# Will this change to a Trainium2 kernel pass its check?

The kernel runs 4 model parts in a row (lintf, samvit, mingru, tinystar) on the 8 cores of one Trainium2 chip. It is written with Tile and Bass and kept as a source tree under src/, which a build step joins into one file. The check builds it, runs it in the instruction-level simulator with the race detector on, and compares the outputs with a reference. The source before the change passes.

## The change

~~~diff
--- a/src/mingru/mlp.py
+++ b/src/mingru/mlp.py
@@ -14,15 +14,15 @@
 def early(p):
     t = p.t
     chain(p, residual(p), [(t("m.order"), t("m.y1")[:, 0:512]), bias_row(p, t("m.rows"), 0, ALL, C.ROWS)], p.bank[RESIDUAL].free, part="first")
-def onto(p, n, mark, bank, free=None):
-    src, dst = p.bank[bank].ap[:, 0 : 4 * C.ROWS].rearrange("p (k r) -> p k r", k=4), p.t("m.yT")[:, n, :, :]
+def onto(p, mark, bank):
+    src, dst = p.bank[bank].ap[:, 0 : 4 * C.ROWS].rearrange("p (k r) -> p k r", k=4), p.t("m.yT")
     m = p.bank[bank].free = p.dve.after(mark).tensor_copy(dst, src)
     outs = [residual(p)[:, j * 128 : j * 128 + 128] for j in range(4)]
-    return add_rows(p, outs, dst, [m, free])
+    return add_rows(p, outs, dst, m)
 def stage(p, trail):
     t, rows = p.t, C.ROWS
     steps = [(r, t("m.gT")[:, r, :]) for r in range(8)]
-    x1 = onto(p, 0, turned_product(p, p.bank[2], t("m.wo"), steps, rows, 4, trail.there), 2)
+    x1 = onto(p, turned_product(p, p.bank[2], t("m.wo"), steps, rows, 4, trail.there), 2)
     spin(p, 1, 6)
     root = t("root")[:, 0:1]
     m = mean_square(p, residual(p), t("m.xn2"), t("root")[:, 1:2], root, C.EPS, x1)
@@ -40,7 +40,7 @@
                 view = lambda bank: bank.ap[:, 0 : 4 * rows].rearrange("p (n r) -> p n r", n=4)
                 g = p.act.after(m).activation(t("m.sg")[:, 4 * c : 4 * c + 4, :], view(p.bank[gb]), FN.Silu)
         hid.append(p.dve.after(m, g).tensor_tensor(t("m.hid")[:, 4 * c : 4 * c + 4, :], view(p.bank[ub]), t("m.sg")[:, 4 * c : 4 * c + 4, :], ALU.mult))
-    steps = [(j, t("m.hid")[:, j, :], hid[j // 4], p.stream.mark("m.down")) for j in range(12)]
-    m = onto(p, 1, turned_product(p, p.bank[0], t("m.down"), steps, rows, 4), 0, xn)
+    steps = [(t("m.hid")[:, j, :], t("m.down")[:, j, :], hid[j // 4], p.stream.mark("m.down")) for j in range(12)]
+    m = chain(p, residual(p), steps, xn, part="next")
     return p.dve.after(m).tensor_copy(t("m.y2"), residual(p))
 
--- a/src/mingru/plan.py
+++ b/src/mingru/plan.py
@@ -43,7 +43,7 @@
         ("m.sg", (128, 12, 40), F32),
         ("m.hid", (128, 12, 40), BF16),
         ("m.y2", (40, 512), BF16),
-        ("m.yT", (128, 2, 4, 40), BF16),
+        ("m.yT", (128, 4, 40), BF16),
     ]),
 ]
 
--- a/src/schedule.py
+++ b/src/schedule.py
@@ -70,10 +70,10 @@
             p.stream.through("m.gate", after=halves.here)
         with p.section("mingru"):
             p.act.engine.preload_act_table(FN.Silu)
-            ahead(p)
             piece = m_windows.stage(p, None)
             pieces = exchange.gather(p, "pieces", t("m.pieces"), t("m.piece").rearrange("p k r -> p (k r)"), piece)
             p.stream.through("m.up", after=pieces.here)
+            ahead(p)
             t_keys.turn(p, range(0, 12), (4, 5, 6, 7), t_keys.double(p))
             warm.spin(p, 1, 7)
             g = m_scan.stage(p, pieces)
~~~

## Review

The change alters m.down's use in src/mingru/mlp.py, the shape of m.yT in src/mingru/plan.py and the place of ahead(p) in src/schedule.py. What does mlp.py hold in full, and which helpers and banks does it use?

~~~text
$ cat -n src/mingru/mlp.py | sed -n '1,60p'
1	from src.common.isa import ALU, FN
2	from src.common.mm import bias_row, chain
3	from src.common.norm import mean_square
4	from src.common.turn import bf16, turn
5	from src.common.thin import add_rows, turned_product
6	from src.common.vectors import FOUR
7	from src.common.warm import spin
8	from src.mingru import config as C
9	ALL = slice(0, 512)
10	RESIDUAL = 7
11	RING = ((1, 2), (3, 4), (5, 6))
12	def residual(p):
13	    return p.bank[RESIDUAL].ap[: C.ROWS, :]
14	def early(p):
15	    t = p.t
16	    chain(p, residual(p), [(t("m.order"), t("m.y1")[:, 0:512]), bias_row(p, t("m.rows"), 0, ALL, C.ROWS)], p.bank[RESIDUAL].free, part="first")
17	def onto(p, n, mark, bank, free=None):
18	    src, dst = p.bank[bank].ap[:, 0 : 4 * C.ROWS].rearrange("p (k r) -> p k r", k=4), p.t("m.yT")[:, n, :, :]
19	    m = p.bank[bank].free = p.dve.after(mark).tensor_copy(dst, src)
20	    outs = [residual(p)[:, j * 128 : j * 128 + 128] for j in range(4)]
21	    return add_rows(p, outs, dst, [m, free])
22	def stage(p, trail):
23	    t, rows = p.t, C.ROWS
24	    steps = [(r, t("m.gT")[:, r, :]) for r in range(8)]
25	    x1 = onto(p, 0, turned_product(p, p.bank[2], t("m.wo"), steps, rows, 4, trail.there), 2)
26	    spin(p, 1, 6)
27	    root = t("root")[:, 0:1]
28	    m = mean_square(p, residual(p), t("m.xn2"), t("root")[:, 1:2], root, C.EPS, x1)
29	    xn = p.dve.after(m).scalar_tensor_tensor(t("m.xn2"), residual(p), root[:rows, :], t("m.gm"), ALU.mult, ALU.mult)
30	    (m,) = turn(p, t("m.xn2"), (0,), (FOUR,), xn)
31	    h2 = p.dve.after(m).tensor_copy(t("m.h2T"), bf16(p.bank[0])[:, 0 : 4 * rows].rearrange("p (k r) -> p k r", k=4))
32	    p.stream.through("t.wv", after=h2)
33	    hid = []
34	    for c, (gb, ub) in enumerate(RING):
35	        for b, w in ((gb, t("m.gate")), (ub, t("m.up"))):
36	            for n in range(4):
37	                j = 4 * c + n
38	                m = chain(p, p.bank[b].ap[:, n * rows : n * rows + rows], [(w[:, k, j * 128 : j * 128 + 128], t("m.h2T")[:, k, :]) for k in range(4)], [h2, p.stream.mark("m.gate", "m.up"), p.bank[b].free])
39	            if b == gb:
40	                view = lambda bank: bank.ap[:, 0 : 4 * rows].rearrange("p (n r) -> p n r", n=4)
41	                g = p.act.after(m).activation(t("m.sg")[:, 4 * c : 4 * c + 4, :], view(p.bank[gb]), FN.Silu)
42	        hid.append(p.dve.after(m, g).tensor_tensor(t("m.hid")[:, 4 * c : 4 * c + 4, :], view(p.bank[ub]), t("m.sg")[:, 4 * c : 4 * c + 4, :], ALU.mult))
43	    steps = [(j, t("m.hid")[:, j, :], hid[j // 4], p.stream.mark("m.down")) for j in range(12)]
44	    m = onto(p, 1, turned_product(p, p.bank[0], t("m.down"), steps, rows, 4), 0, xn)
45	    return p.dve.after(m).tensor_copy(t("m.y2"), residual(p))
~~~

The change moves ahead(p) in src/schedule.py after the through call for m.up. What is ahead, and what order of stream calls and stages surrounds it?

~~~text
$ cat -n src/schedule.py | sed -n '1,80p'
1	from contextlib import ExitStack
2	from src.common import consts, exchange, outputs, slots, warm
3	from src.common.isa import ALU, FN
4	from src.common.program import Program
5	from src.lintf import attend as l_attend
6	from src.lintf import loads as l_loads
7	from src.lintf import mix as l_mix
8	from src.lintf import mlp as l_mlp
9	from src.lintf import plan as l_plan
10	from src.mingru import loads as m_loads
11	from src.mingru import mlp as m_mlp
12	from src.mingru import plan as m_plan
13	from src.mingru import scan as m_scan
14	from src.mingru import windows as m_windows
15	from src.samvit import attend as s_attend
16	from src.samvit import loads as s_loads
17	from src.samvit import mlp as s_mlp
18	from src.samvit import plan as s_plan
19	from src.samvit import scores as s_scores
20	from src.tinystar import attend as t_attend
21	from src.tinystar import keys as t_keys
22	from src.tinystar import loads as t_loads
23	from src.tinystar import mlp as t_mlp
24	from src.tinystar import plan as t_plan
25	from src.tinystar import query as t_query
26	from src.tinystar import total as t_total
27	PLAN = [*consts.PLAN, *slots.PLAN, *l_plan.PLAN, *s_plan.PLAN, *m_plan.PLAN, *t_plan.PLAN]
28	def fill(p, core):
29	    first, second = s_loads.batches(p, core)
30	    m_own, m_late = m_loads.batches(p)
31	    vec, kn, vn, t_first, t_late = t_loads.batches(p, core)
32	    for batches in (first, second, m_own[1:], [kn], m_own[:1], [vec], m_late, t_first, [vn], t_late):
33	        p.stream.add(batches)
34	def ahead(p):
35	    m_scan.ahead(p)
36	    t_query.ahead(p)
37	    p.dve.tensor_scalar(p.t("t.eighth"), p.t("t.rows")[0:2, :], 0.125, None, ALU.mult)
38	def run(tc, ins, outs):
39	    with ExitStack() as stack, tc.manual_schedule():
40	        p = Program(tc, ins, outs, PLAN, stack)
41	        t, nc = p.t, p.nc
42	        p.stream.add(l_loads.batches(p))
43	        side = nc.vector.snap(nc.vector.partition_id() // 4)
44	        p.gathered = slots.gathered(p)
45	        with p.section("lintf"):
46	            p.stream.through("l.rows2")
47	            core = nc.sync.partition_id()
48	            fill(p, core)
49	            consts.make(p)
50	            nc.gpsimd.remote_dma_hostgen_rebase()
51	            k, mine = l_attend.stage(p)
52	            states = exchange.gather(p, "states", t("l.states"), t("l.mine").rearrange("p j f -> p (j f)"), mine)
53	            p.stream.through("s.rows", after=states.here)
54	            y = l_mlp.stage(p, l_mix.stage(p, k, states))
55	            warm.spin(p, 0, 10)
56	            rows = exchange.swap(p, "rows", t("l.pair")[:, 0, :], t("l.pair")[:, 1, :], y)
57	            p.stream.through("s.far", after=rows.here)
58	        with p.section("samvit"):
59	            s_attend.ahead(p)
60	            s_attend.prepare(p)
61	            qk, v = s_attend.stage(p, side)
62	            m_windows.prepare(p)
63	            mT = s_scores.stage(p, qk, v)
64	            heads = exchange.swap(p, "heads", t("s.other"), t("s.mT").rearrange("p j r -> p (j r)"), mT)
65	            p.stream.through("s.down1", after=heads.here)
66	            s_mlp.early(p, mT)
67	            part = s_mlp.stage(p, heads)
68	            exchange.to_first(p, "y0", [(p.gathered["y0"], t("l.pair")[:, 1, :])], None)
69	            halves = exchange.scatter(p, "halves", t("s.halves"), t("s.part"), part, "R (m S j) c -> S (R m j) c", m=4, j=4)
70	            p.stream.through("m.gate", after=halves.here)
71	        with p.section("mingru"):
72	            p.act.engine.preload_act_table(FN.Silu)
73	            ahead(p)
74	            piece = m_windows.stage(p, None)
75	            pieces = exchange.gather(p, "pieces", t("m.pieces"), t("m.piece").rearrange("p k r -> p (k r)"), piece)
76	            p.stream.through("m.up", after=pieces.here)
77	            t_keys.turn(p, range(0, 12), (4, 5, 6, 7), t_keys.double(p))
78	            warm.spin(p, 1, 7)
79	            g = m_scan.stage(p, pieces)
80	            trail = exchange.scatter(p, "trail", t("m.gT"), t("m.g"), g)
~~~

mlp.py lines 43 to 45 show that m.down fed turned_product into bank 0 before and goes straight into residual(p) now; schedule.py lines 34 to 37 show that ahead contains m_scan.ahead, t_query.ahead and one vector instruction. How does chain read its steps, waits and part in src/common/mm.py?

~~~text
$ cat -n src/common/mm.py | sed -n '1,60p'
1	def chain(p, out, steps, ready=None, part=None):
2	    for i, (a, b, *marks) in enumerate(steps):
3	        last = i == len(steps) - 1
4	        lane = p.pe.after(ready, marks)
5	        m = (lane if last else lane.quiet).matmul(out, a, b, start=part != "next" and i == 0, stop=last, skip_group_check=part is not None)
6	    return m
7	def rows_by(xT, w, cols):
8	    return [(xT[:, k, :], w[:, k, cols]) for k in range(xT.shape[1])]
9	def cols_by(xT, w, cols):
10	    return [(w[:, k, cols], xT[:, k, :]) for k in range(xT.shape[1])]
11	def bias_row(p, stack, i, cols, rows):
12	    n = i + 1
13	    return (p.t("ident")[:n, i : i + 1].to_broadcast([n, rows]), stack[:n, cols])
14	def bias_col(p, stack, i, cols, rows):
15	    n = i + 1
16	    return (stack[:n, cols], p.t("ident")[:n, i : i + 1].to_broadcast([n, rows]))
~~~

mm.py lines 2 to 6 show that part "next" keeps start false on each step and that each step waits for ready and for its marks. schedule.py line 35 shows that m_scan.ahead runs first inside ahead. Which instructions does m_scan.ahead issue, on which engines and tiles, and what does m_scan.stage take from it?

~~~text
$ cat -n src/mingru/scan.py | sed -n '1,70p'
1	from src.common.isa import ALU, FN
2	from src.common.mm import chain
3	from src.common.vectors import columns
4	from src.mingru import config as C
5	def ahead(p):
6	    t = p.t
7	    m = columns(p, t("m.cols")[:, 0:2], [(t("m.vec"), [slice(0, 128)])], 2, p.stream.mark("m.vec"), p.act)
8	    p.pool.after(m).tensor_scalar(t("m.cols")[:, 2:3], t("m.cols")[:, 1:2], C.SHIFT, 0.5, ALU.add, ALU.mult)
9	def stage(p, pieces):
10	    t, cols = p.t, p.t("m.cols")
11	    f, u, y = (p.bank[b].ap[:, 0 : C.LENGTH] for b in (4, 5, 6))
12	    x = t("m.pieces").rearrange("p r (k m j) -> p k m r j", k=4, j=4)
13	    over = lambda w: [(w[:, k, :], x[:, k, 0:10, :, :]) for k in range(4)]
14	    mf, mu, my = chain(p, f, over(t("m.wf")), [pieces.there, p.stream.mark("m.wf", "m.wu", "m.wy"), [p.bank[b].free for b in (4, 5, 6)]]), chain(p, u, over(t("m.wu"))), chain(p, y, over(t("m.wy")))
15	    th, keep, feed, trail, side = (t("m." + n) for n in ("th", "keep", "feed", "trail", "side"))
16	    a = p.act.after(mf).activation(th, f, FN.Tanh, bias=cols[:, 2:3], scale=0.5)
17	    k = p.dve.after(a).tensor_scalar(keep, th, 0.5, 0.5, ALU.mult, ALU.add)
18	    b = p.pool.after(a).tensor_scalar(feed, th, -0.5, 0.5, ALU.mult, ALU.add)
19	    d = p.dve.after(mu, b).scalar_tensor_tensor(feed, u, cols[:, 0:1], feed, ALU.add, ALU.mult)
20	    s = p.act.after(my).activation(side, y, FN.Silu)
21	    d = p.dve.after(k, d).tensor_tensor_scan(trail, keep, feed, 0.0, ALU.mult, ALU.add)
22	    split = lambda x, first, n: x[:, first : first + 8 * n].rearrange("p (m s j) -> p s m j", s=8, j=4)
23	    for c, (dst, first, n) in enumerate(((slice(0, C.CRIT), 8 * C.REST, C.CRIT), (slice(C.CRIT, C.ROWS), 0, C.REST))):
24	        out = t("m.g")[:, :, dst].rearrange("p s (m j) -> p s m j", j=4)
25	        m = p.dve.after(d, s).tensor_tensor(out, split(trail, first, n), split(side, first, n), ALU.mult)
26	    return m
~~~

schedule.py line 74 shows that m_windows.stage ran after ahead and comes before it under the change. Which tiles and banks does m_windows use, and does it read anything that ahead writes?

~~~text
$ cat -n src/mingru/windows.py | sed -n '1,70p'
1	from src.common.isa import ALU, FN
2	from src.common.mm import chain
3	from src.common.turn import bf16, turn
4	from src.common.vectors import FOUR
5	from src.mingru import config as C
6	N = C.OWN
7	def prepare(p):
8	    t, ident = p.t, p.t("ident")
9	    p.pool.tensor_tensor(t("m.fold"), ident[:, 0:64], ident[:, 64:128], ALU.add)
10	    p.pool.tensor_copy(t("m.order")[:, 0 : C.CRIT], ident[:N, C.REST : C.ROWS])
11	    p.pool.tensor_copy(t("m.order")[:, C.CRIT : C.ROWS], ident[:N, 0 : C.REST])
12	def stage(p, halves):
13	    t, fold, src = p.t, p.t("m.fold"), p.t("s.halves")
14	    low, twin, high = p.bank[0], p.bank[1], p.bank[2]
15	    a = chain(p, low.ap[:N, :], [(fold, src[:, 0:512])], [halves, low.free])
16	    b = chain(p, twin.ap[:N, :], [(fold, src[:, 0:512])], twin.free)
17	    c = chain(p, high.ap[:N, 0:256], [(fold, src[:, 512:768])], high.free)
18	    y = p.dve.after(a).tensor_copy(t("m.y1")[:, 0:512], low.ap[:N, :])
19	    total, root = t("m.total")[:, 0:1], t("m.total")[:, 1:2]
20	    s = p.act.after(b).activation(t("m.junk"), twin.ap[:N, :], FN.Square, accum_out=total)
21	    s = p.dve.after(s).tensor_scalar(root, total, 1.0 / C.WIDTH, C.EPS, ALU.mult, ALU.add)
22	    s = p.pool.after(s).tensor_tensor(root, root, t("half")[:N, :], ALU.pow)
23	    xn = p.dve.after(y, s).scalar_tensor_tensor(t("m.xn"), t("m.y1")[:, 0:512], root, t("m.ga"), ALU.mult, ALU.mult)
24	    c = p.act.after(c).copy(t("m.y1")[:, 512:768], high.ap[:N, 0:256])
25	    (m,) = turn(p, t("m.xn"), (3,), (FOUR,), xn)
26	    turned = bf16(p.bank[3])[:, 0 : 4 * N].rearrange("p (k r) -> p k r", k=4)
27	    piece = p.dve.after(m).tensor_copy(t("m.piece"), turned[:, :, 0 : C.SENT])
28	    low.free, twin.free, high.free, p.bank[3].free = y, s, c, piece
29	    return piece
~~~

windows.py lines 12 to 29 show banks 0 to 3 written and their free marks set at line 28, with no read of m.cols. Two possible hazards are the residual overwritten before xn and the bank of columns. Which banks and waits does columns use?

~~~text
$ cat -n src/common/vectors.py | sed -n '1,60p'
1	from src.common.isa import BF16
2	def every(step, k, start=0):
3	    return slice(start + k, start + 128 * step, step)
4	FOUR = [every(4, k) for k in range(4)]
5	SIX = [every(6, k) for k in range(6)]
6	JOINED = FOUR + [every(2, k, 512) for k in range(2)]
7	REPEATED = FOUR + [every(2, k) for k in range(2)]
8	def tiled(src, joined=False):
9	    if joined:
10	        return [src[0:512, :].rearrange("(p k) n -> p k n", k=4), src[512:768, :].rearrange("(p k) n -> p k n", k=2)]
11	    return src.rearrange("(p k) n -> p k n", p=128)
12	def pieces(tile, src, first, last, step):
13	    return [(tile[:, k : k + step, :], src[:, k : k + step, :]) for k in range(first, last, step)]
14	def wide_loads(vectors, stack):
15	    return [(stack[i : i + 1, : v.shape[0]], v.rearrange("(a n) -> a n", a=1)) for i, v in enumerate(vectors)]
16	def tall_loads(vectors, stack):
17	    loads, at = [], 0
18	    for v in vectors:
19	        n = v.shape[0] // 128
20	        loads.append((stack[at : at + n, :], v.rearrange("(a n) -> a n", n=128)))
21	        at += n
22	    assert at == stack.shape[0]
23	    return loads
24	def columns(p, cols, parts, bank, ready, lane):
25	    dst = p.bank[bank].ap.bitcast(BF16)
26	    at, todo = 0, [(stack, s) for stack, slices in parts for s in slices]
27	    for i, (stack, s) in enumerate(todo):
28	        rows = stack.shape[0]
29	        step = rows + rows % 2
30	        lane_ = p.pe.after(ready, p.ident_ready, p.bank[bank].free)
31	        m = (lane_ if i == len(todo) - 1 else lane_.quiet).transpose(dst[:, at : at + rows], stack[:, s], p.t("ident")[:rows, :rows])
32	        at += step
33	    src = dst[:, 0:at]
34	    out = lane.after(m).copy(cols[:, 0:at], src) if lane is p.act else lane.after(m).tensor_copy(cols[:, 0:at], src)
35	    p.bank[bank].free = out
36	    return out
~~~

vectors.py lines 30 to 35 show columns waiting for bank.free and setting it anew, with bank 2 chosen in scan.py. How does src/common/program.py define lanes, marks and banks?

~~~text
$ cat -n src/common/program.py | sed -n '1,80p'
1	from contextlib import contextmanager
2	from src.common.arena import Arena
3	from src.common.lanes import EPOCH, Lane
4	from src.common.stream import Stream
5	class Bank:
6	    def __init__(self, ap):
7	        self.ap, self.free = ap, None
8	class Program:
9	    def __init__(self, tc, ins, outs, plan, stack):
10	        self.tc, self.nc = tc, tc.nc
11	        nc = tc.nc
12	        self.ins = {k: v[tuple(slice(None) for _ in v.shape)] for k, v in ins.items()}
13	        self.outs = [v[:, :] for v in outs]
14	        engines = dict(pe=nc.tensor, act=nc.scalar, dve=nc.vector, pool=nc.gpsimd)
15	        self.lanes = {k: Lane(k, e, tc.alloc_semaphore("lane_" + k)) for k, e in engines.items()}
16	        self.pe, self.act, self.dve, self.pool = (self.lanes[k] for k in engines)
17	        self.arena = Arena(tc, plan, stack)
18	        self.pairs = self.arena.pairs
19	        self.bank = [Bank(self.pairs[i // 2][:, i % 2, :]) for i in range(8)]
20	        self.stream = Stream(self)
21	        self.entered = False
22	    def t(self, name):
23	        return self.arena.ap(name)
24	    @contextmanager
25	    def section(self, name):
26	        done = {}
27	        EPOCH[0] += 1
28	        with self.tc.tile_critical(name=name, done=done):
29	            for lane in self.lanes.values():
30	                lane.begin()
31	            for bank in self.bank:
32	                bank.free = None
33	            self.stream.begin()
34	            self.finished, self.foreign = {}, []
35	            yield
36	            self.stream.finish(done)
37	            for sem, count, ap in self.foreign:
38	                done.setdefault((sem, count), []).append(whole(ap))
39	            for lane in self.lanes.values():
40	                assert lane.covered, f"{name}: the last instructions of {lane.name} raise nothing"
41	                if lane.count:
42	                    late = [whole(a) for n, a in lane.touched.items() if n not in self.finished]
43	                    done.setdefault((lane.sem, lane.count), []).extend(late)
44	            for tensor, mark in self.finished.values():
45	                done.setdefault((mark.sem, mark.count), []).append(tensor)
46	    def finish(self, ap, mark):
47	        self.finished[ap.tensor.name] = (whole(ap), mark)
48	def whole(ap):
49	    t = ap.tensor
50	    return t[tuple(slice(None) for _ in t.shape)]
~~~

program.py lines 26 to 45 show bank free marks reset to None per section and an assertion that each lane's last instructions raise a count. How do src/common/lanes.py lanes count, wait and mark coverage?

~~~text
$ cat -n src/common/lanes.py | sed -n '1,38p'
1	EPOCH = [0]
2	class Mark:
3	    def __init__(self, sem, count):
4	        self.sem, self.count, self.epoch = sem, count, EPOCH[0]
5	class Quiet:
6	    def __init__(self, lane):
7	        self.lane = lane
8	    def __getattr__(self, op):
9	        return lambda *args, **how: self.lane.issue(op, False, args, how)
10	class Lane:
11	    def __init__(self, name, engine, sem):
12	        self.name, self.engine, self.sem = name, engine, sem
13	        self.quiet = Quiet(self)
14	        self.begin()
15	    def begin(self):
16	        self.count, self.covered, self.seen, self.touched = 0, True, {}, {}
17	    def after(self, *marks):
18	        for m in marks:
19	            if isinstance(m, (list, tuple)):
20	                self.after(*m)
21	            elif m is not None and m.epoch == EPOCH[0] and self.seen.get(id(m.sem), 0) < m.count:
22	                self.engine.wait_ge(m.sem, m.count)
23	                self.seen[id(m.sem)] = m.count
24	        return self
25	    def issue(self, op, marked, args, how):
26	        for a in (*args, *how.values()):
27	            tensor = getattr(a, "tensor", None)
28	            if tensor is not None and tensor.name not in self.touched:
29	                self.touched[tensor.name] = a
30	        inst = getattr(self.engine, op)(*args, **how)
31	        self.covered = marked
32	        if not marked:
33	            return None
34	        inst.then_inc(self.sem, 1)
35	        self.count += 1
36	        return Mark(self.sem, self.count)
37	    def __getattr__(self, op):
38	        return lambda *args, **how: self.issue(op, True, args, how)
~~~

lanes.py lines 17 to 24 show that after skips marks of an older section. schedule.py lines 75 to 77 show the pieces gather and the m.up loads ahead of ahead's new place. How does src/common/exchange.py wait, and on which engines?

~~~text
$ cat -n src/common/exchange.py | sed -n '1,59p'
1	from concourse.libnrt import CoreAddress, get_dma_mask_from_physical, logical_to_physical_core_id
2	from concourse.replica_groups import get_cc_xor_peer_info
3	from src.common.isa import GROUP
4	from src.common.lanes import Mark
5	CORES_PER_NODE = 128
6	TO_FIRST = 4 * 16 + 4 * 8
7	class Sent:
8	    def __init__(self, here, there):
9	        self.here, self.there = here, there
10	def _semaphores(p, name):
11	    return [p.tc.alloc_semaphore(f"{name}_{end}", fresh=True) for end in ("in", "out")]
12	def _track(p, arrived, n, dst, sent, m, src):
13	    p.foreign += [(arrived, n, dst), (sent, m, src)]
14	    return Sent(Mark(sent, m), Mark(arrived, n))
15	def flat(marks):
16	    if isinstance(marks, (list, tuple)):
17	        return [m for part in marks for m in flat(part)]
18	    return [] if marks is None else [marks]
19	def _broadcast(p, name, dst, src, ready, **how):
20	    arrived, sent = _semaphores(p, name)
21	    pool, last = p.nc.gpsimd, flat(ready)
22	    p.pool.after(last[:-1])
23	    if not p.entered:
24	        how["bir_kernel_barrier"], p.entered = GROUP, True
25	    trigger = pool.remote_dma_broadcast_einops(dst, src, remote_sem=arrived, local_sem=sent, **how)
26	    if last:
27	        trigger.wait_op(last[-1].sem, last[-1].count, "sem-ge")
28	    return _track(p, arrived, trigger.ins.remote_sem_inc(), dst, sent, pool.remote_dma_broadcast_local_sem_inc, src)
29	def gather(p, name, every, mine, ready):
30	    return _broadcast(p, name, every, mine, ready, repeat="R p f -> S p R f")
31	def scatter(p, name, out, mine, ready, pattern="R p S f -> S p R f", **sizes):
32	    return _broadcast(p, name, out, mine, ready, rearrange=pattern, sizes=sizes or None)
33	def swap(p, name, theirs, mine, ready):
34	    arrived, sent = _semaphores(p, name)
35	    pool = p.nc.gpsimd
36	    for arm in pool.switch_core_id(n=CORES_PER_NODE):
37	        peer = get_cc_xor_peer_info(arm.logical, 4)
38	        pool.wait_ge(ready.sem, ready.count)
39	        pool.remote_dma(theirs, mine, remote_sem=arrived, local_sem=sent, pid=peer.peer_pid, routing_id=peer.peer_routing_id, dma_engine_mask=peer.peer_dma_mask)
40	    n = bin(peer.peer_dma_mask).count("1")
41	    return _track(p, arrived, n, theirs, sent, n, mine)
42	def to_first(p, name, pieces, ready):
43	    arrived, sent = _semaphores(p, name)
44	    pool = p.nc.gpsimd
45	    for arm in pool.switch_core_id(n=CORES_PER_NODE):
46	        rank = arm.logical % 8
47	        here, there = (logical_to_physical_core_id(k) for k in (arm.logical, arm.logical - rank))
48	        first, mask = CoreAddress.from_physical(there), get_dma_mask_from_physical(here, there)
49	        for m in flat(ready):
50	            pool.wait_ge(m.sem, m.count)
51	        for gathered, mine in pieces:
52	            pool.remote_dma(gathered[:, rank, :], mine, remote_sem=arrived, local_sem=sent, pid=first.pnc, routing_id=first.rid, dma_engine_mask=mask)
53	        own = len(pieces) * bin(mask).count("1")
54	        if rank:
55	            pool.nop().then_inc(arrived, len(pieces) * TO_FIRST)
56	        if own < len(pieces) * 16:
57	            pool.nop().then_inc(sent, len(pieces) * 16 - own)
58	    for gathered, mine in pieces:
59	        p.foreign += [(arrived, len(pieces) * TO_FIRST, gathered), (sent, len(pieces) * 16, mine)]
~~~

schedule.py line 77 shows t_keys.turn over banks 4 to 7 right after the new place of ahead. Which engines, tiles and waits does src/tinystar/keys.py use?

~~~text
$ cat -n src/tinystar/keys.py | sed -n '1,15p'
1	from src.common.turn import bf16
2	def turn(p, seqs, banks, ready=None):
3	    t = p.t
4	    for n, b in enumerate(seqs):
5	        bank = p.bank[banks[n % len(banks)]]
6	        dst = bf16(bank)[:, 0:384]
7	        for i in range(3):
8	            lane = p.pe.after(ready, bank.free)
9	            src = t("t.kn")[:, b, 2 * i : 2 * i + 2, :].rearrange("p j e -> p (j e)")
10	            m = (lane if i == 2 else lane.quiet).transpose(dst[:, i * 128 : i * 128 + 128], src, t("ident"))
11	        out = t("t.kT")[:, b, :, :].rearrange("p i n -> p (i n)")
12	        bank.free = p.dve.after(m).tensor_copy(out, dst) if n % 2 else p.act.after(m).copy(out, dst)
13	def double(p):
14	    t = p.t
15	    return p.dve.tensor_copy(t("t.kn")[64:128, :, 5, :], t("t.kn")[0:64, :, 5, :])
~~~

keys.py lines 8 to 15 show pe, act and dve marks for t_keys.turn and no pool mark. At scan.py line 16 act reads cols[:, 2:3] after mf alone, though line 8 writes it on pool. Does src/common/warm.py spin wait for anything on pool?

~~~text
$ cat -n src/common/warm.py | sed -n '1,8p'
1	def spin(p, bank, count, after=None):
2	    ident = p.t("ident")
3	    wide = ident.rearrange("p (a n) -> p a n", a=1).to_broadcast([128, 4, 128])
4	    out = p.bank[bank].ap.rearrange("p (a n) -> p a n", a=4)
5	    for i in range(count):
6	        lane = p.pe.after(after, p.bank[bank].free)
7	        m = (lane if i == count - 1 else lane.quiet).matmul(out, ident, wide, start=True, stop=True)
8	    return m
~~~

warm.py line 6 shows spin on bank 1 waiting for twin.free, which windows.py line 28 sets to s, a pool mark now earlier than ahead. Does mean_square in src/common/norm.py finish each read of the residual bank before the mark that xn waits for?

~~~text
$ cat -n src/common/norm.py | sed -n '1,23p'
1	from src.common.isa import ALU, FN
2	def statistics(p, x, chunks, stat, mean, root, eps, ready):
3	    dve, rows = p.dve, x.shape[0]
4	    for i, c in enumerate(chunks):
5	        m = dve.after(ready).bn_stats(stat[:rows, i, :], x[:, c])
6	    m = dve.after(m).bn_aggr(mean[:rows, :], stat[:rows, : len(chunks), :])
7	    m = dve.after(m).tensor_scalar(root[:rows, :], mean[:rows, 1:2], eps, None, ALU.add)
8	    return p.pool.after(m).tensor_tensor(root[:rows, :], root[:rows, :], p.t("half")[:rows, :], ALU.pow)
9	def centred(p, out, x, mean, root, mark):
10	    rows = x.shape[0]
11	    return p.dve.after(mark).tensor_scalar(out, x, mean[:rows, 0:1], root[:rows, :], ALU.subtract, ALU.mult)
12	def centred_halves(p, out, pair, mean, root, shift, mark):
13	    rows = out.shape[0]
14	    low = p.dve.after(mark).tensor_scalar(out[:, 0:512], pair[:, 0, :], mean[:rows, 0:1], root[:rows, :], ALU.subtract, ALU.mult)
15	    m = p.act.after(mark).activation(shift[:rows, :], mean[:rows, 0:1], FN.Identity, scale=root[:rows, :])
16	    m = p.act.after(m).activation(shift[:rows, :], shift[:rows, :], FN.Identity, scale=-1.0)
17	    high = p.act.after(m).activation(out[:, 512:768], pair[:, 1, 0:256], FN.Identity, bias=shift[:rows, :], scale=root[:rows, :])
18	    return [low, high]
19	def mean_square(p, x, junk, total, root, eps, ready):
20	    rows, n = x.shape[0], x.shape[1]
21	    m = p.act.after(ready).activation(junk, x, FN.Square, accum_out=total[:rows, :])
22	    m = p.dve.after(m).tensor_scalar(root[:rows, :], total[:rows, :], 1.0 / n, eps, ALU.mult, ALU.add)
23	    return p.pool.after(m).tensor_tensor(root[:rows, :], root[:rows, :], p.t("half")[:rows, :], ALU.pow)
~~~

norm.py lines 21 to 23 show act reading the residual and dve and pool following, so xn after pool covers that read. Does the check report the unordered pool write and act read of m.cols column 2?

## Verdict

1. The change sends the m.down product straight into the residual bank, shortens m.yT, and moves ahead behind m_windows.stage and the pieces gather.
2. Residual: mm.py line 5 keeps start false. The chain waits for xn, which follows mean_square's act read through dve and pool (norm.py 21 to 23). Closed.
3. Bank 2: columns waits for the free from windows.py 28. Closed.
4. m.cols column 2: pool writes it (scan.py 8) and act reads it as the Tanh bias (scan.py 16), waiting for mf alone. Before, the write preceded the pool pow s (windows.py 22); s led through dve xn, turn, piece, gather and pieces.there to mf.
5. Now the write follows the gather trigger on pool. The spin wait on bank 1 is still s, which is now older than the write; t_keys gives act and dve marks. The pool mark b (scan.py 18) comes after the read.
6. This weighs most: nothing read orders the write with the read. The detector likely reports a data race, though the value is likely written in time.

Forecast: data race.

## The check

~~~text
tile_stack_lintf_samvit_mingru_tinystar.py: 46 modules, 1575 lines
E   concourse.bass_interp.WorkerRaceCondition: Worker process crashed during simulation: 1 (exit code 1), 4 (exit code 1), 5 (exit code 1), 7 (exit code 1), 8 (exit code 1)
E   Worker 1 raised bass_rust.RaceCondition: Single-core race (core 0)
E   READ(timed_kernel/m.cols_2383) without proper synchronization with prior op WRITE(timed_kernel/m.cols_2383) which is Pool instruction #20, but this READ is only synchronized with Pool instructions through #19.
E   Prior Instruction I-2389 :  PL TensorScalarPtr wait:S[lane_act]>=65 out=[dt.float32@timed_kernel/m.cols_2383_set+2:[[3, 128], [1, 1]]] in=[dt.float32@timed_kernel/m.cols_2383_set+1:[[3, 128], [1, 1]], 1.5, 0.5] op0=AluOpType.add reverse0=False op1=AluOpType.mult reverse1=False apply_transpose=False is_tensor_scalar_addr=False is_scalar_tensor_tensor=False is_tensor_tensor_scan=False negate_second_output=False  update:S[lane_pool]++1 layer=timed_kernel
E   Current Instruction I-2515 : ACT Activation wait:S[lane_pe]>=84 out=[dt.float32@timed_kernel/m.th_2509_set:[[320, 128], [1, 320]]] in=[dt.float32@pair2_set:[[1024, 128], [1, 320]], dt.float32@timed_kernel/m.cols_2383_set+2:[[3, 128], [1, 1]], 0.5, 0] func=ActivationFunctionType.Tanh  update:S[lane_act]++1 layer=timed_kernel
E   Prior WRITE AP: PhysicalAccessPattern(ap=[[3, 128], [1, 1]], offset=2, dtype=dt.float32, dynamic_ap_info=None, memref='timed_kernel/m.cols_2383', memsetref='timed_kernel/m.cols_2383_set', shape_register=None, bass_ap=None)
E   Current READ AP: PhysicalAccessPattern(ap=[[3, 128], [1, 1]], offset=2, dtype=dt.float32, dynamic_ap_info=None, memref='timed_kernel/m.cols_2383', memsetref='timed_kernel/m.cols_2383_set', shape_register=None, bass_ap=None)
E   Shadow view of prior WRITE:834
E   Shadow view of current READ:834
E   Prior Instruction Traceback:
E     File "test_sim_stack_lintf_samvit_mingru_tinystar.py", line 1161, in test_tile_stack_lintf_samvit_mingru_tinystar
E       _rtest()
E     File "test_sim_stack_lintf_samvit_mingru_tinystar.py", line 867, in test_tile_stack_lintf_samvit_mingru_tinystar
E       _ret = tile_stack_lintf_samvit_mingru_tinystar_kernel(tc, ins, outs)
E     File "src/main.py:16, in tile_stack_lintf_samvit_mingru_tinystar_kernel
E       schedule__run(tc, ins, outs)
E     File "src/schedule.py:76, in schedule__run
E       schedule__ahead(p)
E     File "src/schedule.py:35, in schedule__ahead
E       mingru_scan__ahead(p)
E     File "src/mingru/scan.py:8, in mingru_scan__ahead
E       p.pool.after(m).tensor_scalar(t("m.cols")[:, 2:3], t("m.cols")[:, 1:2], mingru_config__SHIFT, 0.5, common_isa__ALU.add, common_isa__ALU.mult)
E     File "src/common/lanes.py:38, in <lambda>
E       return lambda *args, **how: self.issue(op, True, args, how)
E     File "src/common/lanes.py:30, in issue
E       inst = getattr(self.engine, op)(*args, **how)
E   Current Instruction Traceback:
E     File "test_sim_stack_lintf_samvit_mingru_tinystar.py", line 1161, in test_tile_stack_lintf_samvit_mingru_tinystar
E       _rtest()
E     File "test_sim_stack_lintf_samvit_mingru_tinystar.py", line 867, in test_tile_stack_lintf_samvit_mingru_tinystar
E       _ret = tile_stack_lintf_samvit_mingru_tinystar_kernel(tc, ins, outs)
E     File "src/main.py:16, in tile_stack_lintf_samvit_mingru_tinystar_kernel
E       schedule__run(tc, ins, outs)
E     File "src/schedule.py:79, in schedule__run
E       g = mingru_scan__stage(p, pieces)
E     File "src/mingru/scan.py:16, in mingru_scan__stage
E       a = p.act.after(mf).activation(th, f, common_isa__FN.Tanh, bias=cols[:, 2:3], scale=0.5)
E     File "src/common/lanes.py:38, in <lambda>
E       return lambda *args, **how: self.issue(op, True, args, how)
E     File "src/common/lanes.py:30, in issue
E       inst = getattr(self.engine, op)(*args, **how)
E   caused by RuntimeError: in instruction I-2515: OpDebugInfo(OpDebugInfoData { op_name: None, tensorizer_id: None, filename: Some("tile_stack_lintf_samvit_mingru_tinystar.py"), lineno: Some(94), bass_funcname: Some("common_lanes__Lane.issue"), kernel_name: Some("test_tile_stack_lintf_samvit_mingru_tinystar:timed_kernel"), 
E   (The other workers' errors are in this exception's `raised`, and on stderr.)
1 failed
~~~

## Finding the cause

The check reports a data race: Pool instruction 20, scan.py line 8, writes m.cols column 2, and the Activation of scan.py line 16 waits for lane_pe alone. Is any attribute p.shift already in use in src, and which other attributes carry marks across functions?

~~~text
$ grep -rnE 'p\.shift|p\.(zeros|doubled|ident_ready)' src
src/tinystar/query.py:18:    p.zeros = [pool.memset(t("t.qq"), 0.0), pool.memset(t("t.pr")[:, :, 1, 320:384], 0.0)]
src/tinystar/query.py:38:    p.doubled = p.dve.tensor_copy(t("t.wk")[:, :, 1, :], t("t.wk")[:, :, 0, :])
src/tinystar/query.py:53:            marks.append(p.act.after(s, p.zeros).copy(dst, part) if src is swapped else p.dve.after(s, p.zeros).tensor_copy(dst, part))
src/tinystar/query.py:59:    k = chain(p, kb.ap[:, 0:B], cols_by(t("t.hT"), wk, slice(0, 128)) + [bias_col(p, t("t.rows"), C.ROW_K, slice(0, 128), B)], [hT, p.doubled])
src/tinystar/loads.py:17:    out = np.zeros((8, 12, 96), np.float32)
src/tinystar/attend.py:23:        m = p.act.after(top, p.zeros).activation(t("t.pr")[:, g, half, 0:n], pair[:, half, 0:n], FN.Exp, bias=t("t.top")[:, g : g + 1], accum_out=t("t.tot")[:, g, half : half + 1])
src/common/consts.py:15:    p.ident_ready = pool.after(a).affine_select(ident, ident, [[-1, 128]], ALU.not_equal, 1.0, base=0, channel_multiplier=1)
src/common/vectors.py:30:        lane_ = p.pe.after(ready, p.ident_ready, p.bank[bank].free)
src/lintf/attend.py:47:    spin(p, 6, 10, p.ident_ready)
~~~

The grep shows no p.shift in src, and that p.zeros and p.doubled carry marks between functions in the same manner. The patch keeps the mark of scan.py line 8 in p.shift and adds it to the wait of line 16. Does the changed kernel pass with this wait?

The message names m.cols: the Pool TensorScalarPtr of src/mingru/scan.py line 8, Pool instruction 20, writes column 2, and the ACT Activation of scan.py line 16 reads it as bias, synchronized with Pool only through 19. Line 16 waits for mf, a pe mark. Before the change, ahead came first, so the pool pow of src/mingru/windows.py line 22 stood behind that write, and its mark s led through xn, the turn and the pieces gather to the chains of scan.py line 14. The change moved ahead(p) in src/schedule.py from above m_windows.stage to below the m.up through call, now line 76. The write then stands behind both s and the gather trigger on pool, and the mark that line 8 returns was dropped.

~~~diff
--- a/src/mingru/scan.py
+++ b/src/mingru/scan.py
@@ -5,7 +5,7 @@
 def ahead(p):
     t = p.t
     m = columns(p, t("m.cols")[:, 0:2], [(t("m.vec"), [slice(0, 128)])], 2, p.stream.mark("m.vec"), p.act)
-    p.pool.after(m).tensor_scalar(t("m.cols")[:, 2:3], t("m.cols")[:, 1:2], C.SHIFT, 0.5, ALU.add, ALU.mult)
+    p.shift = p.pool.after(m).tensor_scalar(t("m.cols")[:, 2:3], t("m.cols")[:, 1:2], C.SHIFT, 0.5, ALU.add, ALU.mult)
 def stage(p, pieces):
     t, cols = p.t, p.t("m.cols")
     f, u, y = (p.bank[b].ap[:, 0 : C.LENGTH] for b in (4, 5, 6))
@@ -13,7 +13,7 @@
     over = lambda w: [(w[:, k, :], x[:, k, 0:10, :, :]) for k in range(4)]
     mf, mu, my = chain(p, f, over(t("m.wf")), [pieces.there, p.stream.mark("m.wf", "m.wu", "m.wy"), [p.bank[b].free for b in (4, 5, 6)]]), chain(p, u, over(t("m.wu"))), chain(p, y, over(t("m.wy")))
     th, keep, feed, trail, side = (t("m." + n) for n in ("th", "keep", "feed", "trail", "side"))
-    a = p.act.after(mf).activation(th, f, FN.Tanh, bias=cols[:, 2:3], scale=0.5)
+    a = p.act.after(mf, p.shift).activation(th, f, FN.Tanh, bias=cols[:, 2:3], scale=0.5)
     k = p.dve.after(a).tensor_scalar(keep, th, 0.5, 0.5, ALU.mult, ALU.add)
     b = p.pool.after(a).tensor_scalar(feed, th, -0.5, 0.5, ALU.mult, ALU.add)
     d = p.dve.after(mu, b).scalar_tensor_tensor(feed, u, cols[:, 0:1], feed, ALU.add, ALU.mult)
~~~

The check likely passes: act then waits for the pool count of the m.cols write, the write itself waits only for an earlier act copy, so no cycle arises, and the residual chain keeps its waits and values.

~~~text
tile_stack_lintf_samvit_mingru_tinystar.py: 46 modules, 1575 lines
Relative error of output 0 in the simulator: 2.730e-03
Relative error of output 1 in the simulator: 4.127e-03
Relative error of output 2 in the simulator: 5.168e-03
Relative error of output 3 in the simulator: 6.173e-03
1 passed
~~~

The fix was run again with one part left out at a time (lines of the changed kernel):
- src/mingru/scan.py:8: needed; without it: E   AttributeError: 'common_program__Program' object has no attribute 'shift'
- src/mingru/scan.py:16: needed; without it: E   concourse.bass_interp.WorkerRaceCondition: Worker process crashed during simulation: 1 (exit code 1), 2 (exit code 1), 3 (exit code 1), 5 (exit code 1), 8 (exit code 1)

## Why

In src/mingru/scan.py, line 8 writes column 2 of m.cols on pool, and line 16 read it on act as the Tanh bias, waiting only for mf, a pe mark. Before the change, the pool pow in src/mingru/windows.py line 22 followed that write, and its mark s led through xn, the turn and the gather to mf. Moving ahead(p) in src/schedule.py put the write behind pow and gather trigger. The check raised RaceCondition on m.cols: the write was Pool instruction 20, the read synchronized through 19. Adding the write's mark, p.shift, to line 16 made the check pass; without that wait, WorkerRaceCondition returned.

In these runs the bias read held when its waits led back to the write's own mark or a later pool mark, and failed when they reached only earlier pool instructions.

Read before the verdict: src/mingru/mlp.py:1-60, src/schedule.py:1-80, src/common/mm.py:1-60, src/mingru/scan.py:1-70, src/mingru/windows.py:1-70, src/common/vectors.py:1-60, src/common/program.py:1-80, src/common/lanes.py:1-38, src/common/exchange.py:1-59, src/tinystar/keys.py:1-15, src/common/warm.py:1-8, src/common/norm.py:1-23.
